# Will this change to a Trainium2 kernel pass its check?

The kernel runs 3 model parts in a row (gemma, jetmoe, whisper) on the 8 cores of one Trainium2 chip. It is written with Tile and Bass and kept as a source tree under src/, which a build step joins into one file. The check builds it, runs it in the instruction-level simulator with the race detector on, and compares the outputs with a reference. The source before the change passes.

## The change

~~~diff
--- a/src/jetmoe/plan.py
+++ b/src/jetmoe/plan.py
@@ -42,7 +42,7 @@
 DOWN_BANKS = ((0, 3), (3, 3), (6, 2), (8, 2), (10, 3), (13, 3))
 CUT_BANKS = ({DVE: 0, ACT: 1}, {DVE: 2, ACT: 3}, {DVE: 4}, {ACT: 5})
 TURN_BANKS = ((6, 7), (0, 1), (2, 3), (4, 5))
-SUM_BANKS = ({DVE: 2, ACT: 3}, {DVE: 6, ACT: 7}, {ACT: 0}, {ACT: 1})
-LATE_BANKS = (0, 1)
+SUM_BANKS = ({DVE: 2, ACT: 3}, {DVE: 6, ACT: 7}, {ACT: 6}, {ACT: 7})
+LATE_BANKS = (6, 7)
 LATE, KEPT = ("own", "small", "y_recv_last", "y_send_last"), ("near", "next", "own_last")
 
--- a/src/whisper/body.py
+++ b/src/whisper/body.py
@@ -24,7 +24,7 @@
     play(k, order, STAGES, background=k.bg)
 def first_residual(k):
     k.res1 = residual(k, k.xb, 4, 0, "x1")
-    o_projection(k, lambda: play_units(k, "K21 T30"), lambda: play_units(k, "T31"))
+    o_projection(k, lambda: play_units(k, "K40 T50"), lambda: play_units(k, "T51"))
 def second_residual(k):
     k.res2 = residual(k, k.x1f, 5, 2, "x2", more=6)
 def load_middle(k, n):
@@ -50,13 +50,14 @@
 def self_attention(k, finish):
     k.nc.scalar.preload_act_table_set("natural_log_exp_and_others")
     k.lnA, out = feature_columns(k, "tokens", k.rowsA, "lnA", "lnA", F32, NK)
+    play_units(k, "k_bias T00 T01 T10 K00 T11 K01 K10 K11 settle")
     ln1_normalize(k)
     out()
     next_loads(k)
-    keep_warm(k, 5, 4)
-    ln1_transpose(k)
     finish()
     keep_warm(k, 2, 4)
+    ln1_transpose(k)
+    keep_warm(k, 4, 4)
     constants(k)
     qkv_bias(k)
     out = residual_columns(k)
@@ -66,22 +67,21 @@
     more_constants(k)
     evacuate_qk(k)
     order = """
-        swap_c project:2 turn T00 T01 scores:0 scores:1 take_v k_bias K00a K01a warm:2:0 softmax:0 softmax:1
-        turn_p:0:1 warm:1:0 mix:0:1 gather_O K00b turn_c T10 scores:2 T11 softmax:2 K01b T20 turn_p:2 warm:1:4
-        mix:2 gather_C
+        swap_c project:2 turn T20 T21 scores:0 scores:1 take_v M0 softmax:0 softmax:1 K20 turn_p:0:1 warm:1:0 mix:0:1
+        gather_O T30 turn_c T31 scores:2 K21 softmax:2 K30 K31 turn_p:2 warm:1:4 mix:2 gather_C
     """
     play_units(k, order)
 def keys(k):
     k.vn = k.tile("w_out", "vn", [128, NF, 320])
     k.late = late_weights(k)
     order = """
-        row_tables late_constants K10 K11 T21 load_middle:0 M0 own K20 residual1 norms K30 load_middle:1
-        T40 K31 fold_cq
+        row_tables late_constants M2 load_middle:0 T40 T41 own residual1 norms load_middle:1 K41 fold_cq
     """
     play_units(k, order)
     k.bg.loads += k.late
+    k.bg.rate = 2
     order = """
-        T41 M2 spread_cq K40 swap_k:0:4 T50 T51 K41 cross_q K50- K51- M4- v_bias- swap_cq q_tiles settle swap_k:4:6
+        K50 spread_cq swap_k:0:4 K51 M4 cross_q v_bias- swap_cq q_tiles settle swap_k:4:6
     """
     play_units(k, order)
     k.kv_banks[:] = KV_BANKS[1]
--- a/src/whisper/loads.py
+++ b/src/whisper/loads.py
@@ -44,15 +44,15 @@
     mid = ins["w_o"][:, :].rearrange("(i r) c -> i r c", r=320)[:, 128:192].rearrange("i (s q) c -> i s (q c)", q=2)
     w_o = [Load([k.w_oO], [(k.w_oO[:, 0::2], wo[0:128]), (k.w_oO[:, 1::2], wo[192:320])])]
     w_o += [load(k.w_oC, mid, k.w_oC[:].rearrange("p q c -> p (q c)"))]
-    k.stream.section("ld_whisper", [*qkv, mem(0), *halves(k.w_ck, wck), mem(1)], in_flight=lambda i: 1)
-    k.next_loads = [*w_o, mem(2), mem(3)]
-    k.middle_loads = [[mem(4), mem(5)], halves(k.w_cv, wcv)]
+    k.stream.section("ld_whisper", [mem(0), *halves(k.w_ck, wck), mem(1), *qkv, mem(2)])
+    k.next_loads = [mem(3), *w_o, mem(4), mem(5)]
+    k.middle_loads = [[], halves(k.w_cv, wcv)]
 def next_loads(k):
     k.stream.section("ld_whisper2", k.next_loads, after=k.mark["x"], in_flight=lambda i: IN_FLIGHT)
 def late_weights(k):
     ins = k.ins
     k.w_cq = k.tile("w_cq", "w_cq", [P, NK, CW])
-    k.middle_loads[0].insert(1, load(k.w_cq, runs(ins["w_cq"][:, :])))
+    k.middle_loads[0].append(load(k.w_cq, runs(ins["w_cq"][:, :])))
     k.w_coO = k.tile("w_out", "w_coO", [P, N_CORES, CW])
     k.w_coC = k.tile("w_out", "w_coC", [64, 4, CW])
     wco = ins["w_co"][:, :].rearrange("(i r) c -> r i c", r=320)
~~~

## Review

No result has been printed yet. The change moves loads, PSUM bank tables and the order of units in src/whisper/body.py. This read asks how body.py sequences self_attention and keys before the change.

~~~text
$ cat -n src/whisper/body.py | sed -n '1,80p'
1	from src.common.exchange import open_exchange
2	from src.common.hw import F32
3	from src.common.order import play
4	from src.common.products import keep_warm
5	from src.common.vectors import feature_columns
6	from src.whisper.columns import residual, residual_columns
7	from src.whisper.config import NF, NK
8	from src.whisper.cross_attn import (
9	    co_projection, cross_mix, cross_norm, cross_out, cross_scores, cross_softmax, cross_spread, cross_transpose,
10	    gather_cmix,
11	)
12	from src.whisper.cross_kv import kv_units, swap_k, swap_v
13	from src.whisper.cross_q import cross_q, cross_q_tiles, cross_qc_tile, fold_cq, spread_cq, swap_cq
14	from src.whisper.loads import first_loads, first_vectors, late_weights, next_loads, small_loads
15	from src.whisper.mlp import exchange_partials, final_residual, fold_up, gather_output, mlp, reduce_columns
16	from src.whisper.plan import KV_BANKS
17	from src.whisper.self_attn import (
18	    evacuate_qk, evacuate_v, gather_mixC, gather_mixO, ln1_normalize, ln1_transpose, o_projection, project_qkv,
19	    self_mix, self_mix_transpose, self_scores, self_softmax, self_transposes, self_transposes_c, swap_c,
20	)
21	from src.whisper.vectors import constants, late_constants, mask, more_constants, qkv_bias, row_tables
22	SENDS = 20
23	def play_units(k, order):
24	    play(k, order, STAGES, background=k.bg)
25	def first_residual(k):
26	    k.res1 = residual(k, k.xb, 4, 0, "x1")
27	    o_projection(k, lambda: play_units(k, "K21 T30"), lambda: play_units(k, "T31"))
28	def second_residual(k):
29	    k.res2 = residual(k, k.x1f, 5, 2, "x2", more=6)
30	def load_middle(k, n):
31	    k.stream.behind(k.middle_loads[n], k.bg.last)
32	def settle_units(k):
33	    k.bg.settle()
34	STAGES = dict(
35	    warm=keep_warm, more_constants=more_constants, row_tables=row_tables, late_constants=late_constants,
36	    swap_c=swap_c, project=project_qkv, take_v=evacuate_v, turn=self_transposes, turn_c=self_transposes_c,
37	    scores=self_scores, softmax=self_softmax, turn_p=self_mix_transpose, mix=self_mix, gather_O=gather_mixO,
38	    gather_C=gather_mixC, residual1=first_residual, residual2=second_residual, load_middle=load_middle,
39	    settle=settle_units, fold_cq=fold_cq, spread_cq=spread_cq, cross_q=cross_q, swap_cq=swap_cq, swap_k=swap_k,
40	    q_tiles=cross_q_tiles, qc_tile=cross_qc_tile, swap_v=swap_v, cross_scores=cross_scores,
41	    cross_softmax=cross_softmax, norm=cross_norm, turn_cross=cross_transpose, spread_norm=cross_spread,
42	)
43	def first_stages(k):
44	    first_vectors(k)
45	    small_loads(k)
46	def connect(k):
47	    received = k.received_tiles()
48	    k.ex = open_exchange(k, received, SENDS, 1, "b", patient=False)
49	    k.seen = [t for t in received if t is not k.OUT]
50	def self_attention(k, finish):
51	    k.nc.scalar.preload_act_table_set("natural_log_exp_and_others")
52	    k.lnA, out = feature_columns(k, "tokens", k.rowsA, "lnA", "lnA", F32, NK)
53	    ln1_normalize(k)
54	    out()
55	    next_loads(k)
56	    keep_warm(k, 5, 4)
57	    ln1_transpose(k)
58	    finish()
59	    keep_warm(k, 2, 4)
60	    constants(k)
61	    qkv_bias(k)
62	    out = residual_columns(k)
63	    project_qkv(k, 0)
64	    project_qkv(k, 1)
65	    out()
66	    more_constants(k)
67	    evacuate_qk(k)
68	    order = """
69	        swap_c project:2 turn T00 T01 scores:0 scores:1 take_v k_bias K00a K01a warm:2:0 softmax:0 softmax:1
70	        turn_p:0:1 warm:1:0 mix:0:1 gather_O K00b turn_c T10 scores:2 T11 softmax:2 K01b T20 turn_p:2 warm:1:4
71	        mix:2 gather_C
72	    """
73	    play_units(k, order)
74	def keys(k):
75	    k.vn = k.tile("w_out", "vn", [128, NF, 320])
76	    k.late = late_weights(k)
77	    order = """
78	        row_tables late_constants K10 K11 T21 load_middle:0 M0 own K20 residual1 norms K30 load_middle:1
79	        T40 K31 fold_cq
80	    """
~~~

The lines showed the order of units and that K and T units come from kv_units in src/whisper/cross_kv.py. This read asks how those units use banks and tiles.

~~~text
$ cat -n src/whisper/cross_kv.py | sed -n '1,80p'
1	from src.common.hw import ACT, ALU, BF16, DVE, F32, P, ts
2	from src.common.order import Background
3	from src.common.products import accumulate, combine, take, take_shifted, transpose_all
4	from src.common.vectors import feature_blocks
5	from src.whisper.config import HF, NF, NK
6	from src.whisper.plan import KV_BANKS
7	from src.whisper.vectors import vector_units
8	def frames(f):
9	    return slice(P * f, P * f + P)
10	def transposes(k, f, half):
11	    def unit():
12	        ps = k.psum("memT", [P, 5, P], BF16, half)
13	        mem = feature_blocks(k.mem[f][:], NK)[:, ts(half, 5), :]
14	        last = transpose_all(k.nc, k.c.ident[:], [(ps[:, a, :], mem[:, a, :]) for a in range(5)])
15	        dst = k.memT[:, 5 * half : 5 * half + 5, frames(f)]
16	        return last, lambda: take(k.nc, (DVE, ACT)[half], dst, ps[:])
17	    return unit
18	def k_heads(k, f, n, bank):
19	    cell = {}
20	    dst, bias = k.kn[:, HF * n + P * f : HF * n + P * f + P], k.b_ckf[:, n : n + 1]
21	    cols = slice(192 * n, 192 * n + 128)
22	    def multiply(half):
23	        pairs = [(k.w_ck[half][:, a, cols], k.memT[:, 5 * half + a, frames(f)]) for a in range(5)]
24	        return accumulate(k.nc, cell["ps"][:], pairs, start=half == 0, stop=half == 1)
25	    def first():
26	        cell["ps"] = k.psum(bank(), [P, P])
27	        return multiply(0), None
28	    def second():
29	        last, ps = multiply(1), cell["ps"]
30	        return last, lambda: take_shifted(k.nc, (DVE, ACT)[n], dst, ps[:], bias)
31	    def whole():
32	        first()
33	        return second()
34	    return first, second, whole
35	def k_middle(k, f, bank):
36	    def unit():
37	        ps = k.psum(bank(), [P, P])
38	        for a in range(NK):
39	            for b in range(2):
40	                k.nc.tensor.matmul(
41	                    ps[64 * b : 64 * b + 64, :], lhsT=k.w_ck[a // 5][:, a % 5, 128:192],
42	                    rhs=k.memT[:, a, frames(f + b)], start=a == 0, stop=a == NK - 1,
43	                )
44	        def out():
45	            for b in range(2):
46	                rows = slice(64 * b, 64 * b + 64)
47	                take_shifted(k.nc, ACT, k.kco[0:64, frames(f + b)], ps[rows, :], k.b_ckf[rows, 2:3])
48	        return None, out
49	    return unit
50	def v_frames(k, f, bank):
51	    cell = {}
52	    def multiply(half):
53	        pairs = [(k.memT[:, a, frames(f)], k.w_cv[a // 5][:, a % 5, :]) for a in range(5 * half, 5 * half + 5)]
54	        return accumulate(k.nc, cell["ps"][:], pairs, start=half == 0, stop=half == 1)
55	    def first():
56	        cell["ps"] = k.psum(bank(), [P, 320])
57	        return multiply(0), None
58	    def second():
59	        last, ps = multiply(1), cell["ps"]
60	        return last, lambda: combine(k.nc, k.vn[:, f, :], ps[:], k.b_cvb[:], ALU.add)
61	    return first, second
62	def kv_units(k):
63	    k.kco = k.tile("vectors", "kco", [P, HF])
64	    k.b_ckf = k.tile("vectors", "b_ckf", [P, 3], F32)
65	    k.kv_banks = list(KV_BANKS[0])
66	    def bank():
67	        k.kv_banks.append(k.kv_banks.pop(0))
68	        return k.kv_banks[-1]
69	    units = dict(zip(("k_bias", "norms", "own", "v_bias"), vector_units(k, bank)))
70	    for f in range(NF):
71	        v = v_frames(k, f, bank)
72	        for n in range(2):
73	            units[f"T{f}{n}"] = transposes(k, f, n)
74	            for part, unit in zip(("a", "b", ""), k_heads(k, f, n, bank)):
75	                units[f"K{f}{n}{part}"] = unit
76	            units[f"V{f}{n}"] = v[n]
77	        if f % 2 == 0:
78	            units[f"M{f}"] = k_middle(k, f, bank)
79	    return Background(k.stream, units, reads)
80	def reads(name):
~~~

The diff showed a changed first stream section in src/whisper/loads.py without in_flight. This read asks which tiles the loads fill and in what order before the change.

~~~text
$ cat -n src/whisper/loads.py | sed -n '1,80p'
1	from src.common.hw import N_CORES, P
2	from src.common.stream import Load, load, load_in_steps
3	from src.common.vectors import row, runs, tiles_of
4	from src.whisper.config import CW, D, HF, IN_FLIGHT, NK, NM, UP
5	def first_vectors(k):
6	    ins = k.ins
7	    k.rowsA = k.tile("vectors", "rowsA", [2, D])
8	    k.b_qkv = k.tile("vectors", "b_qkv", [1, 3, CW])
9	    k.b_ck = k.tile("vectors", "b_ck_row", [1, 320])
10	    pieces = [(k.rowsA[n : n + 1], row(ins[s][:])) for n, s in enumerate(("g_a", "b_a"))]
11	    pieces += [(k.b_qkv[:, n], row(ins["b_" + s][:])) for n, s in enumerate("qkv")]
12	    k.stream.aside(*pieces, (k.b_ck[:], row(ins["b_ck"][:])))
13	def small_loads(k):
14	    ins = k.ins
15	    k.rowsB = k.tile("vectors", "rowsB", [4, D])
16	    k.rowsO = k.tile("vectors", "rowsO", [3, CW])
17	    k.b_cv = k.tile("vectors", "b_cv_row", [1, 320])
18	    k.b_cq = k.tile("vectors", "b_cq_row", [1, CW])
19	    k.b_up = k.tile("vectors", "b_up_row", [1, UP])
20	    rows = [(k.rowsB[n : n + 1], row(ins[s][:])) for n, s in enumerate(("g_c", "b_c", "g_m", "b_m"))]
21	    loads = [Load([k.rowsB], rows)]
22	    rest = [(k.rowsO[n : n + 1], row(ins[s][:])) for n, s in enumerate(("b_o", "b_co", "b_down"))]
23	    rest += [(k.b_cv[:], row(ins["b_cv"][:])), (k.b_cq[:], row(ins["b_cq"][:])), (k.b_up[:], row(ins["b_up"][:]))]
24	    k.stream.section("small", [*loads, Load([k.rowsO, k.b_cv, k.b_cq, k.b_up], rest)])
25	def first_loads(k):
26	    ins, tile = k.ins, k.tile
27	    k.w_qkv = [tile(region, "w_" + n, [P, NK, CW]) for n, region in (("q", "memT"), ("k", "memT"), ("v", "w_v"))]
28	    k.w_oC = tile("w_v", "w_oC", [P, 2, CW])
29	    k.mem = [tile("frames", f"mem{f}", [P, D]) for f in range(3)]
30	    k.w_ck = [tile("frames", f"w_ck{n}", [P, 5, 320]) for n in range(2)]
31	    k.kn = tile("frames", "kn", [P, 2 * HF])
32	    k.memT = tile("memT", "memT", [P, NK, HF])
33	    k.w_cv = [tile("w_cv", f"w_cv{n}", [P, 5, 320]) for n in range(2)]
34	    k.mem += [tile("memT", "mem3", [P, D])] + [tile("frames_last", f"mem{f}", [P, D]) for f in (4, 5)]
35	    k.w_oO = tile("frames_last", "w_oO", [P, N_CORES, CW])
36	    memr = tiles_of(ins["mem"][:, :])
37	    wck, wcv = runs(ins["w_ck"][:, :]), runs(ins["w_cv"][:, :])
38	    wo = ins["w_o"][:, :].rearrange("(i r) c -> r i c", r=320)
39	    def mem(f):
40	        return load(k.mem[f], memr[:, f])
41	    def halves(tiles, src):
42	        return [load(t, src[:, 5 * n : 5 * n + 5]) for n, t in enumerate(tiles)]
43	    qkv = [load(w, runs(ins["w_" + s][:, :])) for w, s in zip(k.w_qkv, "qkv")]
44	    mid = ins["w_o"][:, :].rearrange("(i r) c -> i r c", r=320)[:, 128:192].rearrange("i (s q) c -> i s (q c)", q=2)
45	    w_o = [Load([k.w_oO], [(k.w_oO[:, 0::2], wo[0:128]), (k.w_oO[:, 1::2], wo[192:320])])]
46	    w_o += [load(k.w_oC, mid, k.w_oC[:].rearrange("p q c -> p (q c)"))]
47	    k.stream.section("ld_whisper", [*qkv, mem(0), *halves(k.w_ck, wck), mem(1)], in_flight=lambda i: 1)
48	    k.next_loads = [*w_o, mem(2), mem(3)]
49	    k.middle_loads = [[mem(4), mem(5)], halves(k.w_cv, wcv)]
50	def next_loads(k):
51	    k.stream.section("ld_whisper2", k.next_loads, after=k.mark["x"], in_flight=lambda i: IN_FLIGHT)
52	def late_weights(k):
53	    ins = k.ins
54	    k.w_cq = k.tile("w_cq", "w_cq", [P, NK, CW])
55	    k.middle_loads[0].insert(1, load(k.w_cq, runs(ins["w_cq"][:, :])))
56	    k.w_coO = k.tile("w_out", "w_coO", [P, N_CORES, CW])
57	    k.w_coC = k.tile("w_out", "w_coC", [64, 4, CW])
58	    wco = ins["w_co"][:, :].rearrange("(i r) c -> r i c", r=320)
59	    k.w_up = k.tile("w_out", "w_up_sb", [P, NK, UP])
60	    k.w_down = k.tile("w_down", "w_down_sb", [P, NM, D])
61	    wd = runs(ins["w_down"][:, :])
62	    co = [(k.w_coO[:, 0::2], wco[0:128]), (k.w_coO[:, 1::2], wco[192:320]), (k.w_coC[:], wco[128:192])]
63	    up = load_in_steps(k.w_up, runs(ins["w_up"][:, :]), 1)
64	    halves = [(m, slice(lo, lo + 640)) for m in range(NM) for lo in (0, 640)]
65	    down = [(k.w_down[:, m, at], wd[:, m, at]) for m, at in halves]
66	    return [Load([], [piece]) for piece in [*co, *up.pieces, *down]]
~~~

Loads showed w_q, w_k, memT and mem3 in one region named memT, while T00 would now come before project_qkv. This read asks how src/whisper/plan.py places these tiles and which banks KV_BANKS names.

~~~text
$ cat -n src/whisper/plan.py | sed -n '1,80p'
1	from src.common.arena import SLOT, area
2	REGIONS = dict(
3	    frames=area("D3"),
4	    memT=area("H0"),
5	    w_cv=area("D2", SLOT, 6400),
6	    frames_last=area("D0", 4768, SLOT),
7	    w_v=area("D2", 0, 3840),
8	    more=area("D2", 3840, 4352),
9	    vectors=area("F", 0, 11264),
10	    w_cq=area("H2", 19520, 3200),
11	    w_out=area("H1"),
12	    w_down=area("C", 0, 12800),
13	    probs=area("D1"),
14	    far=area("F G", 13920, 10656),
15	    near=area("A B", 0, 5120),
16	    tokens=area("H2", 0, 19520),
17	    x1=area("C", 12800, 5184),
18	    x2=area("D0", 4768 + SLOT, 5472),
19	)
20	BANKS = dict(
21	    lnA=5, hT=7, hT_act=5, b_qkv=2, x_columns=3, qk=6, v=7, qkT=5, qkcT=7, scores=(6, 5, 7), pT=6, mix=5,
22	    x_new=(5, 6), gram=7,
23	    memT=(0, 1), cq_rows=0, cq_spread=5, cq=7, cqT=7, cqcT=5,
24	    cross_scores=(0, 3), cross_pT=(0, 1, 3, 4), norm=0, cross_mix=(2, 5),
25	    up_rows=4, up=(0, 1, 2, 3, 4), down=(7, 5, 0), token_row=6, x_rows=7, reduced=4,
26	)
27	KV_BANKS = ([2, 3, 4], [6, 7])
~~~

Units run through play and Background of src/common/order.py. This read asks how play orders matmuls and evacuations, what the minus sign and settle do, and what rate and loads change.

~~~text
$ cat -n src/common/order.py | sed -n '1,80p'
1	def run(steps, count=None):
2	    while count is None or count > 0:
3	        try:
4	            next(steps)
5	        except StopIteration:
6	            return
7	        if count is not None:
8	            count -= 1
9	def play(k, order, stages, steps=(), background=None):
10	    for word in order.split():
11	        name, *args = word.rstrip("*-").split(":")
12	        if name in steps:
13	            run(steps[name], None if word.endswith("*") else 1)
14	        elif background is not None and name in background.units:
15	            background.unit(name, load=not word.endswith("-"))
16	        else:
17	            stages[name](k, *(int(arg) if arg.isdigit() else arg for arg in args))
18	class Background:
19	    def __init__(self, stream, units, reads):
20	        self.stream, self.units, self.reads = stream, units, reads
21	        self.evacuate, self.pending, self.last = None, None, None
22	        self.loads, self.rate = [], 1
23	    def unit(self, name, load=True):
24	        assert self.pending not in self.reads(name), (self.pending, name)
25	        last, evacuate = self.units.pop(name)()
26	        self.settle()
27	        self.evacuate, self.pending, self.last = evacuate, name, last or self.last
28	        if self.loads and load:
29	            self.stream.behind(self.loads[: self.rate], self.last)
30	            del self.loads[: self.rate]
31	    def settle(self):
32	        if self.evacuate:
33	            self.evacuate()
34	        self.evacuate, self.pending = None, None
~~~

whisper/plan.py named areas through src/common/arena.py. This read asks how areas, SLOT and tiles are laid out so that overlaps between memT, w_q, w_k and mem3 can be computed.

~~~text
$ cat -n src/common/arena.py | sed -n '1,80p'
1	from math import prod
2	from src.common.hw import BANK, BF16, BYTES, F32
3	SBUF_BYTES = 212832
4	GRAIN = 32
5	SLOT = 8192
6	AREAS = dict(
7	    constants=2080,
8	    A=4576,
9	    B=3840,
10	    C=17984,
11	    D0=18432,
12	    D1=18432,
13	    D2=18432,
14	    D3=18432,
15	    E=9216,
16	    F=18432,
17	    G=9216,
18	    H0=24576,
19	    H1=24576,
20	    H2=24576,
21	)
22	def area(names, at=0, size=None):
23	    order, names = list(AREAS), names.split()
24	    first = order.index(names[0])
25	    assert order[first : first + len(names)] == names, names
26	    whole = sum(AREAS[name] for name in names)
27	    size = whole - at if size is None else size
28	    assert at + size <= whole, (names, at, size)
29	    return sum(AREAS[name] for name in order[:first]) + at, size
30	assert sum(AREAS.values()) <= SBUF_BYTES
31	class Arena:
32	    def __init__(self, sbuf, psum):
33	        self.sbuf, self.psum = sbuf, psum
34	        self.live = []
35	        self.held = {}
36	        self.banks = 0
37	    def place(self, owner, lo, hi, name, shape, dtype):
38	        for a, b, other, tile in self.live:
39	            assert hi <= a or b <= lo, f"{owner} {name} [{lo}, {hi}) would land on {other} {tile} [{a}, {b})"
40	        self.live.append((lo, hi, owner, name))
41	        return self.sbuf.tile(list(shape), dtype, name=f"{owner[0]}_{name}", offset=lo)
42	    def release(self, owner):
43	        self.live = [one for one in self.live if one[2] != owner]
44	    def bank(self, bank, shape, dtype, name):
45	        n = -(-prod(shape[1:]) * BYTES[dtype] // BANK)
46	        taken = self.held.keys() & set(range(bank, bank + n))
47	        assert not taken, f"{name} on banks {taken}, which {self.held} hold"
48	        self.banks += 1
49	        return self.psum.tile(list(shape), dtype, name=f"{name}_{self.banks}", offset=bank * BANK)
50	class Map:
51	    def __init__(self, arena, layer, regions, banks=()):
52	        self.arena, self.layer, self.regions, self.banks = arena, layer, regions, dict(banks)
53	        self.used = dict.fromkeys(regions, 0)
54	    def tile(self, region, name, shape, dtype=BF16):
55	        (base, size), at = self.regions[region], self.used[region]
56	        n = (prod(shape[1:]) * BYTES[dtype] + GRAIN - 1) // GRAIN * GRAIN
57	        assert at + n <= size, f"{self.layer} {region} is full at {name}: {at} + {n} > {size}"
58	        self.used[region] = at + n
59	        return self.arena.place((self.layer, region), base + at, base + at + n, name, shape, dtype)
60	    def free(self, *regions):
61	        for region in regions:
62	            self.used[region] = 0
63	            self.arena.release((self.layer, region))
64	    def close(self):
65	        self.free(*self.regions)
66	        self.let_go()
67	    def hold(self, banks, shape, dtype=F32):
68	        tiles = [self.arena.bank(bank, shape, dtype, f"{self.layer}_held") for bank in banks]
69	        self.arena.held |= dict.fromkeys(banks, self.layer)
70	        return tiles
71	    def let_go(self, *banks):
72	        for bank in banks or [bank for bank, layer in self.arena.held.items() if layer == self.layer]:
73	            del self.arena.held[bank]
74	    def bank(self, use, shape, dtype=F32, turn=0):
75	        banks = self.banks[use] if isinstance(use, str) else use
76	        bank = banks if isinstance(banks, int) else banks[turn % len(banks)]
77	        return self.arena.bank(bank, shape, dtype, f"{self.layer}_{use if isinstance(use, str) else 'bank'}")
~~~

The regions and banks are checked by live ranges and held banks in arena.py. The unit k_bias now comes before constants in self_attention. This read asks what src/whisper/vectors.py defines for k_bias, constants, row_tables and late_constants.

~~~text
$ cat -n src/whisper/vectors.py | sed -n '1,80p'
1	import concourse.bass as bass
2	from src.common.constants import mask_later, where
3	from src.common.hw import ACT, ALU, AX, BF16, DVE, F32, P
4	from src.common.products import product, take
5	from src.common.vectors import feature_columns, spread
6	from src.whisper.config import CW, NA, NB, NK, T, TC
7	def mask(k):
8	    pool, k.mask = k.nc.gpsimd, k.tile("tokens", "mask", [T, T])
9	    pool.memset(k.mask[:], 0.0)
10	    mask_later(pool, k.mask[:])
11	def constants(k):
12	    nc = k.nc
13	    k.second = k.tile("tokens", "second", [1, 2])
14	    nc.vector.memset(k.second[:, 0:1], 0.0)
15	    nc.vector.memset(k.second[:, 1:2], 1.0)
16	    k.QA, k.QB, k.QC = (k.tile("tokens", n, [P, 120]) for n in ("QA", "QB", "QC"))
17	    for t in (k.QA, k.QB, k.QC):
18	        nc.vector.memset(t[:], 0.0)
19	def more_constants(k):
20	    k.every16 = k.tile("tokens", "every16", [P, 16])
21	    with k.nc.allow_low_precision("sums of one 1 and zeros"):
22	        k.nc.vector.tensor_reduce(
23	            out=k.every16[:], in_=k.c.ident[:].rearrange("p (r s) -> p s r", s=16), axis=AX, op=ALU.add
24	        )
25	def late_constants(k):
26	    for t in (k.kco, k.kcr):
27	        k.nc.gpsimd.memset(t[64:128, :], 0.0)
28	    k.mark["cleared"] = k.nc.gpsimd.memset(k.OUT[:], 0.0)
29	def row_tables(k):
30	    pool = k.nc.gpsimd
31	    k.sel = k.tile("tokens", "sel", [120, 2, P])
32	    k.tok = k.tile("tokens", "tok", [120, 2, T])
33	    k.tokC = k.tile("tokens", "tokC", [120, TC])
34	    pool.memset(k.sel[:], 1.0)
35	    pool.memset(k.tok[:], 0.0)
36	    pool.memset(k.tokC[:], 0.0)
37	    for j, n in enumerate((NA, NB)):
38	        where(pool, k.sel[:, j, 0:64], ALU.is_ge, 0.0, n - 1, -1, 0)
39	        where(pool, k.sel[:, j, 64:128], ALU.is_ge, 0.0, -n, 1, 0)
40	        cols = k.tok[:, j, 0:NA] if j == 0 else k.tok[:, j, NA:T]
41	        where(pool, cols, ALU.not_equal, 1.0, 0, 1, -1)
42	        where(pool, cols, ALU.not_equal, 1.0, -n, 1, -1)
43	    where(pool, k.tokC[:], ALU.not_equal, 1.0, -2 * NB, 1, -1)
44	def qkv_bias(k):
45	    ps = spread(k, k.b_qkv[:], "b_qkv", n=T)
46	    k.b_qkvb = k.tile("tokens", "b_qkv_bc", [T, 3, CW])
47	    take(k.nc, ACT, k.b_qkvb[:], ps[:])
48	def own_columns(k, m):
49	    return bass.ds(k.col0 + m, CW // 2, 2)
50	def vector_units(k, bank):
51	    nc, ident = k.nc, k.c.ident
52	    def k_bias():
53	        ps = k.psum(bank(), [P, 3])
54	        one = k.c.ones[0:1, 0:1]
55	        for n in range(2):
56	            product(nc, ps[:, n : n + 1], k.b_ck[:, 192 * n : 192 * n + 128], one)
57	        for lo in (0, 64):
58	            product(nc, ps[lo : lo + 64, 2:3], k.b_ck[:, 128:192], one)
59	        return None, lambda: take(nc, DVE, k.b_ckf[:], ps[:])
60	    def norms():
61	        k.lnB, out = feature_columns(k, "tokens", k.rowsB, "lnB", bank(), BF16, NK)
62	        return None, out
63	    def own():
64	        ps = k.psum(bank(), [80, 2, 7])
65	        for m in range(2):
66	            product(nc, ps[:, m, 0:4], k.rowsB[:, own_columns(k, m)], ident[:4, :4])
67	            product(nc, ps[:, m, 4:7], k.rowsO[:, m::2], ident[:3, :3])
68	        k.own = k.tile("tokens", "own", [80, 2, 7], F32)
69	        return None, lambda: take(nc, DVE, k.own[:], ps[:])
70	    def v_bias():
71	        ps = spread(k, k.b_cv[:], bank())
72	        k.b_cvb = k.tile("w_out", "b_cv_bc", [P, 320])
73	        return None, lambda: take(nc, ACT, k.b_cvb[:], ps[:])
74	    return k_bias, norms, own, v_bias
~~~

The bank tables are changed in jetmoe/plan.py. This grep asks where SUM_BANKS, hold and let_go are used in src.

~~~text
$ grep -rnE 'SUM_BANKS|LATE_BANKS|CUT_BANKS|TURN_BANKS|DOWN_BANKS|\.hold\(|let_go|\bLATE\b|KEPT|\.psum\(|\.bank\(' src
src/jetmoe/down.py:6:from src.jetmoe.plan import CUT_BANKS, DOWN_BANKS, TURN_BANKS
src/jetmoe/down.py:9:    return Sums(k.bank, DOWN_BANKS, CAP, STRIDE)
src/jetmoe/down.py:31:    if which not in CUT_BANKS[g]:
src/jetmoe/down.py:33:    b, sums = CUT_BANKS[g][which], down_sums(k)
src/jetmoe/down.py:34:    at, n = DOWN_BANKS[b]
src/jetmoe/down.py:43:    nc.tensor.wait_ge(p.cut[g], len(CUT_BANKS[g]))
src/jetmoe/down.py:44:    if g and TURN_BANKS[g] == TURN_BANKS[g - 1]:
src/jetmoe/down.py:46:    for u, b in enumerate(TURN_BANKS[g]):
src/jetmoe/down.py:56:    src, dst = k.bank[TURN_BANKS[g][u]][:].bitcast(BF16)[:, 0 : n * P], k.y_send[i][:, u, at : at + n * P]
src/jetmoe/body.py:16:from src.jetmoe.plan import LATE
src/jetmoe/body.py:144:    k.map.let_go()
src/jetmoe/body.py:145:    k.free(*LATE)
src/jetmoe/layer.py:23:        self.bank = self.map.hold(range(N_BANKS), [P, 512])
src/jetmoe/route.py:36:    ps = k.psum("route", [P, 512])
src/jetmoe/plan.py:42:DOWN_BANKS = ((0, 3), (3, 3), (6, 2), (8, 2), (10, 3), (13, 3))
src/jetmoe/plan.py:43:CUT_BANKS = ({DVE: 0, ACT: 1}, {DVE: 2, ACT: 3}, {DVE: 4}, {ACT: 5})
src/jetmoe/plan.py:44:TURN_BANKS = ((6, 7), (0, 1), (2, 3), (4, 5))
src/jetmoe/plan.py:45:SUM_BANKS = ({DVE: 2, ACT: 3}, {DVE: 6, ACT: 7}, {ACT: 0}, {ACT: 1})
src/jetmoe/plan.py:46:LATE_BANKS = (0, 1)
src/jetmoe/plan.py:47:LATE, KEPT = ("own", "small", "y_recv_last", "y_send_last"), ("near", "next", "own_last")
src/jetmoe/combine.py:6:from src.jetmoe.plan import SUM_BANKS
src/jetmoe/combine.py:10:    width, (_, at) = GROUPS[g][1] * P // len(SUM_BANKS[g]), in_batch(g)
src/jetmoe/combine.py:11:    for n, (which, b) in enumerate(SUM_BANKS[g].items()):
src/whisper/cross_attn.py:11:    s = k.psum("cross_scores", [120, 3, 512], turn=j)
src/whisper/cross_attn.py:45:    so = k.psum("norm", [P, T + TC])
src/whisper/cross_attn.py:54:        k.oT, k.oC = k.psum("cross_mix", [P, T]), k.psum("cross_mix", [64, TC], turn=1)
src/whisper/cross_q.py:9:    rows = k.psum("cq_rows", [2, CW])
src/whisper/cross_q.py:20:    ps = k.psum("cq_spread", [T, 2, CW])
src/whisper/cross_q.py:26:    ps = k.psum("cq", [T, CW])
src/whisper/cross_q.py:46:    ptc = k.psum("cqcT", [64, TC])
src/whisper/cross_kv.py:12:        ps = k.psum("memT", [P, 5, P], BF16, half)
src/whisper/cross_kv.py:26:        cell["ps"] = k.psum(bank(), [P, P])
src/whisper/cross_kv.py:37:        ps = k.psum(bank(), [P, P])
src/whisper/cross_kv.py:56:        cell["ps"] = k.psum(bank(), [P, 320])
src/whisper/mlp.py:11:        k.upgb_ps = k.psum("up_rows", [P, NM, 2])
src/whisper/mlp.py:20:    ups = [k.psum("up", [P, T], turn=m) for m in range(NM)]
src/whisper/mlp.py:21:    dn = [k.psum("down", [P, hi - lo, T], turn=b) for b, (lo, hi) in enumerate(PARTS)]
src/whisper/mlp.py:62:    pt = k.psum("x_rows", [T, 2, 80])
src/whisper/mlp.py:96:    ps = k.psum("reduced", [T, CW])
src/whisper/vectors.py:53:        ps = k.psum(bank(), [P, 3])
(76 lines in all)
~~~

The lines showed let_go at body.py line 144. This read asks what stands around it, to the end of src/jetmoe/body.py.

~~~text
$ cat -n src/jetmoe/body.py | sed -n '128,185p'
128	        finish_batch(k, i)
129	        hand_on(k, i)
130	    between()
131	    for g in BATCHES[LAST]:
132	        start_sums(k, g)
133	    k.rows[LAST] = send_rows(k, LAST)
134	    k.ex_root.meet(*k.finished)
135	    k.ex.settle()
136	    overflow_check(k)
137	    collect(k, AHEAD)
138	def finish_batch(k, i):
139	    k.ex.arrive(k.rows[i])
140	    for g in BATCHES[i]:
141	        finish_sums(k, g)
142	def finish_last(k):
143	    finish_batch(k, LAST)
144	    k.map.let_go()
145	    k.free(*LATE)
~~~

The lines showed between() placed before start_sums of LAST. The unit own is still pending when residual1 starts. This read asks whether src/whisper/columns.py reads k.own.

~~~text
$ cat -n src/whisper/columns.py | sed -n '1,70p'
1	from src.common.hw import ALU, DVE, F32
2	from src.common.norms import rsqrt_by_exp, sum_of_parts, variance_of_sums
3	from src.common.products import combine, scaled_sum, take, take_scaled, take_shifted, turned
4	from src.whisper.config import D, EPS, T
5	from src.whisper.vectors import own_columns
6	def residual_columns(k):
7	    ps = turned(k, "x_columns", [k.x[:, own_columns(k, m)] for m in range(2)])
8	    k.xb = k.tile("tokens", "xb", [80, 2, T], F32)
9	    return lambda: take(k.nc, DVE, k.xb[:], ps[:])
10	def residual(k, res, bias, gain, name, more=None):
11	    nc, own = k.nc, lambda m, n: k.own[:, m, n : n + 1]
12	    scaled = k.tile(name, name + "_g", [80, 2, T], F32)
13	    for m in range(2):
14	        take_shifted(nc, DVE, res[:, m, :], res[:, m, :], own(m, bias))
15	        take_scaled(nc, DVE, scaled[:, m, :], res[:, m, :], own(m, gain))
16	    final = res
17	    if more is not None:
18	        final = k.tile(name, name + "_final", [80, 2, T], F32)
19	        for m in range(2):
20	            take_shifted(nc, DVE, final[:, m, :], res[:, m, :], own(m, more))
21	    return res, scaled, k.own[:, :, gain], final
22	def project_columns(k, tiles, split, res, name, X, ST, waiting, meanwhile):
23	    nc, tile = k.nc, k.tile
24	    full_res, scaled, gain, final_res = res
25	    yps = [k.psum("x_new", [80, T], turn=m) for m in range(2)]
26	    half = tile(name, name + "h", [80, 2, T])
27	    order = [(m, n) for m in range(2) for n in range(split)]
28	    order += [(m, n) for m in range(2) for n in range(split, len(tiles))]
29	    for m, n in order:
30	        if (m, n) == (0, split):
31	            waiting()
32	        w, act = tiles[n]
33	        nc.tensor.matmul(yps[m][:], lhsT=w[:, m::2], rhs=act, start=n == 0, stop=n == len(tiles) - 1)
34	    for m in range(2):
35	        scaled_sum(nc, half[:, m, :], yps[m][:], gain[:, m : m + 1], scaled[:, m, :])
36	    gather_x(k, half, X)
37	    raw = tile(name, name + "r", [80, 2, T])
38	    for m in range(2):
39	        combine(nc, raw[:, m, :], yps[m][:], full_res[:, m, :], ALU.add)
40	    meanwhile()
41	    gr = k.psum("gram", [T, T + 1])
42	    for m in range(2):
43	        fl = dict(stop=m == 1, skip_group_check=True)
44	        nc.tensor.matmul(gr[:, 0:T], lhsT=raw[:, m, :], rhs=raw[:, m, :], start=m == 0, **fl)
45	        nc.tensor.matmul(gr[:, T : T + 1], lhsT=raw[:, m, :], rhs=k.c.ones[0:80, 0:1], start=False, **fl)
46	    st, junk = tile(name, name + "_st", [T, 2], F32), tile(name, name + "_junk", [T, T], F32)
47	    scaled_sum(nc, junk[:], gr[:, 0:T], 1.0 / D, k.c.ident32[:T, :T], op=ALU.mult, accum_out=st[:, 1:2])
48	    take_scaled(nc, DVE, st[:, 0:1], gr[:, T : T + 1], -1.0 / D)
49	    k.ex.gather(ST[:], st[:])
50	    k.mark[name + "s"] = k.ex.last_trigger
51	    full = tile(name, name + "f", [80, 2, T], F32)
52	    for m in range(2):
53	        combine(nc, full[:, m, :], yps[m][:], final_res[:, m, :], ALU.add)
54	    return full
55	def gather_x(k, half, dst):
56	    k.ex.everyone(
57	        dst[:].rearrange("p (a m) t -> p a (m t)", m=2), half[:].rearrange("q m t -> q (m t)"),
58	        "R (s a) f -> S (R s) a f", sizes=dict(s=16, a=5),
59	    )
60	def token_sums(k, ST, name):
61	    st = k.tile("tokens", name + "_tot", [T, 4], F32)
62	    sum_of_parts(k.nc, st[:, 0:2], ST[:])
63	    return st, st[:, 0:1]
64	def token_variance(k, st):
65	    minus_mean, mean_square, mean, variance = (st[:, n : n + 1] for n in range(4))
66	    variance_of_sums(k.nc, minus_mean, mean_square, mean, variance, EPS)
67	    return variance
68	def token_stats(k, ST, name):
69	    st, minus_mean = token_sums(k, ST, name)
70	    rstd = k.tile("tokens", name + "_rstd", [T, 1], F32)
~~~

columns.py lines 14 and 15 read k.own inside residual, and vectors.py line 69 defers the write of k.own. This grep asks where LATE_BANKS, KEPT and let_go are used.

~~~text
$ grep -rnE 'LATE_BANKS|KEPT|let_go|finish_last|start_sums|finish_sums|\bAHEAD\b|BATCHES =|token_path|def between|recompute_dense' src
src/jetmoe/body.py:6:from src.jetmoe.combine import collect, finish_sums, hand_on, send_rows, start_sums
src/jetmoe/body.py:8:    AHEAD, BATCHES, BLOCKS_BEFORE, COMPLETE, DOWN, E, LAST, ND, N_GROUPS, N_PIECES, SEND_BEHIND, SENDS, TB,
src/jetmoe/body.py:15:from src.jetmoe.overflow import recompute_dense
src/jetmoe/body.py:117:        recompute_dense(k)
src/jetmoe/body.py:123:    k.rows = {i: send_rows(k, i) for i in AHEAD}
src/jetmoe/body.py:125:    for i in AHEAD:
src/jetmoe/body.py:127:            start_sums(k, g)
src/jetmoe/body.py:132:        start_sums(k, g)
src/jetmoe/body.py:137:    collect(k, AHEAD)
src/jetmoe/body.py:141:        finish_sums(k, g)
src/jetmoe/body.py:142:def finish_last(k):
src/jetmoe/body.py:144:    k.map.let_go()
src/jetmoe/config.py:28:BATCHES = ((0,), (1,), (2, 3))
src/jetmoe/config.py:29:AHEAD, LAST = (0, 1), 2
src/jetmoe/overflow.py:7:from src.jetmoe.combine import own_rows, own_terms, start_sums
src/jetmoe/overflow.py:9:    AHEAD, BATCHES, CAP, D, E, EPS, LAST, ND, NF, OWN, ROWS, T, TB, WIN, batch_columns,
src/jetmoe/overflow.py:35:def recompute_dense(k):
src/jetmoe/overflow.py:121:    for i in AHEAD:
src/jetmoe/overflow.py:131:        start_sums(k, g, own_rows)
src/jetmoe/plan.py:46:LATE_BANKS = (0, 1)
src/jetmoe/plan.py:47:LATE, KEPT = ("own", "small", "y_recv_last", "y_send_last"), ("near", "next", "own_last")
src/jetmoe/combine.py:17:def start_sums(k, g, terms_of=own_terms):
src/jetmoe/combine.py:22:def finish_sums(k, g):
src/whisper/body.py:123:def token_path(k, finish, collect, stores):
src/schedule.py:9:from src.jetmoe.config import AHEAD, D as MOE_WIDTH, LAST, TB
src/schedule.py:13:from src.jetmoe.plan import KEPT, LATE, LATE_BANKS
src/schedule.py:48:        moe.map.let_go(*(bank for bank in range(N_BANKS) if bank not in LATE_BANKS))
src/schedule.py:49:        moe.free(*(region for region in moe.map.regions if region not in (*LATE, *KEPT)))
src/schedule.py:50:        whisper_body.token_path(
src/schedule.py:51:            text, lambda: jetmoe_body.finish_last(moe), lambda: collect(moe, (LAST,)),
src/schedule.py:52:            (lambda: store_moe(moe, AHEAD), lambda: store_moe(moe, (LAST,))),
src/schedule.py:58:    def between(n):
src/schedule.py:68:    def between(t):
src/common/arena.py:66:        self.let_go()
src/common/arena.py:71:    def let_go(self, *banks):
~~~

The list showed batch 1 as group 1 and LAST as groups 2 and 3. No line shown so far tells how a read of a tile before its first write is treated. This grep asks where lib/concourse speaks of uninitialized or unwritten reads.

~~~text
$ grep -rnE '[Uu]ninit|unwritten|never written|before (it is|being) written|read before|no writer|without (a )?(prior )?write' lib/concourse
(library or docs, not printed)
~~~

The grep pointed to bass_interp_rust.pyi line 462, on a check that is on by default and can be switched off: while it is on, a read raises if it meets bytes that were not last written through the tensor it reads. schedule.py lines 48 to 52 run token_path after non-late banks are released.

## Verdict

1. The change moves K, T and M units earlier, reorders loads and moves JetMoE's late sums to banks 6 and 7.
2. Banks: groups 0 and 1 finish before LAST starts (jetmoe/body.py 125 to 132). Before finish, the units use banks 0 to 4 and lnA bank 5; hT in bank 7 follows finish.
3. SBUF: memT follows w_q and w_k in its region (loads.py 27, 32), without overlap.
4. Late loads: three loading units at rate 2 issue six, as six at rate 1 did.
5. The risk that weighs most is own. Its unit writes k.own only in a deferred evacuation (vectors.py 68 to 69), which Background emits when the next unit settles (order.py 23 to 34). Before, K20 stood between own and residual1 and settled it.
6. Now residual1 follows own directly. first_residual calls residual before o_projection plays K40 (body.py 26 to 27), and columns.py 14 to 15 read k.own on DVE. The write comes later, with K40. The tile is new and unwritten; by bass_interp_rust.pyi 462 such a read raises while the check described there is on, as it is by default, so the outcome is likely a bad read.

Forecast: bad read.

## The check

~~~text
tile_stack_gemma_jetmoe_whisper_b.py: 50 modules, 3210 lines
E   concourse.bass_interp.WorkerFailure: Worker process crashed during simulation: 3 (exit code 1), 5 (exit code 1), 6 (exit code 1), 8 (exit code 1)
E   Worker 3 raised RuntimeError: Attempt to read data for sbuf tensor whisper_own_9154 (id: 352) accessed memory that's potentially conflicting with
E     - jetmoe_sg_4796 (debug: Some(OpDebugInfo(OpDebugInfoData { op_name: None, tensorizer_id: None, filename: Some("tile_stack_gemma_jetmoe_whisper_b.py"), lineno: Some(69), bass_funcname: Some("common_arena__Arena.place"), kernel_name: Some("test_tile_stack_gemma_jetmoe_whisper_b:timed_kernel"), 
E    [len(self.mem_ids) = 394]
E   caused by RuntimeError: in instruction I-9157: OpDebugInfo(OpDebugInfoData { op_name: None, tensorizer_id: None, filename: Some("tile_stack_gemma_jetmoe_whisper_b.py"), lineno: Some(571), bass_funcname: Some("common_products__take_shifted"), kernel_name: Some("test_tile_stack_gemma_jetmoe_whisper_b:timed_kernel"), 
E   (The other workers' errors are in this exception's `raised`, and on stderr.)
1 failed
~~~

## Finding the cause

The check reported a read of whisper_own through take_shifted that found bytes of jetmoe_sg. This grep asks which line of the changed src/whisper/body.py plays own and residual1, and which lines bear settle.

~~~text
$ grep -rnE 'own residual1|settle|K40 T50' src/whisper/body.py
27:    o_projection(k, lambda: play_units(k, "K40 T50"), lambda: play_units(k, "T51"))
32:def settle_units(k):
33:    k.bg.settle()
39:    settle=settle_units, fold_cq=fold_cq, spread_cq=spread_cq, cross_q=cross_q, swap_cq=swap_cq, swap_k=swap_k,
53:    play_units(k, "k_bias T00 T01 T10 K00 T11 K01 K10 K11 settle")
78:        row_tables late_constants M2 load_middle:0 T40 T41 own residual1 norms load_middle:1 K41 fold_cq
84:        K50 spread_cq swap_k:0:4 K51 M4 cross_q v_bias- swap_cq q_tiles settle swap_k:4:6
92:        V00 V01 V10 V11 settle swap_v:0:2 cross_scores:0 qc_tile cross_softmax:0
93:        V20 V21 settle swap_v:2:3 cross_scores:1 cross_softmax:1
98:        V30 V31 settle swap_v:3:4 V40- V41- settle swap_v:4:5 norm:0 V50- V51- settle swap_v:5:6
119:    k.ex.settle()
~~~

Line 78 of src/whisper/body.py plays own and residual1 with no unit or settle between, so the deferred write of k.own is still held back. Does a settle between the two let the check pass?

The message names a read of whisper_own that finds bytes of jetmoe_sg, in take_shifted. Unit own in src/whisper/vectors.py (lines 63 to 69) creates k.own and returns the DVE copy into it as a deferred evacuation. Background.unit in src/common/order.py emits that copy when the next unit is played, or at settle. residual in src/whisper/columns.py line 14 reads k.own through take_shifted. Before the change K20 stood between own and residual1 and emitted the copy. Line 78 of src/whisper/body.py now places residual1 directly behind own, and the next unit, K40, is played inside o_projection after residual. The read is therefore emitted ahead of the write and meets the old JetMoE bytes of that memory.

~~~diff
--- a/src/whisper/body.py
+++ b/src/whisper/body.py
@@ -75,7 +75,7 @@
     k.vn = k.tile("w_out", "vn", [128, NF, 320])
     k.late = late_weights(k)
     order = """
-        row_tables late_constants M2 load_middle:0 T40 T41 own residual1 norms load_middle:1 K41 fold_cq
+        row_tables late_constants M2 load_middle:0 T40 T41 own settle residual1 norms load_middle:1 K41 fold_cq
     """
     play_units(k, order)
     k.bg.loads += k.late
~~~

The copy into k.own is emitted before residual reads it, so the error about whisper_own should disappear. K40 then finds no pending unit, which its assertion permits. The check likely passes, although slot waits of the earlier transposes were not traced completely.

~~~text
tile_stack_gemma_jetmoe_whisper_b.py: 50 modules, 3210 lines
Relative error of output 0 in the simulator: 8.000e-03
Relative error of output 1 in the simulator: 9.049e-03
Relative error of output 2 in the simulator: 1.021e-02
1 passed
~~~

## Why

In src/whisper/vectors.py the unit own allocates k.own but hands back the DVE copy into it as a deferred evacuation. Background.unit in src/common/order.py emits that copy when the next unit is played, or Background.settle does. The change put residual1 directly behind own in src/whisper/body.py. residual (src/whisper/columns.py, line 14) reads k.own through take_shifted, while the next unit, K40, is played later, inside o_projection. The read was thus emitted ahead of the copy, and worker 3 reported a read of whisper_own potentially conflicting with jetmoe_sg. With the single word settle added between own and residual1, the check passed with the rest of the change kept.

Reading k.own in residual1 held where K20 or a settle between own and residual1 emitted the pending copy, and failed where neither stood there.

Read before the verdict: src/whisper/body.py:1-80, src/whisper/cross_kv.py:1-80, src/whisper/loads.py:1-80, src/whisper/plan.py:1-80, src/common/order.py:1-80, src/common/arena.py:1-80, src/whisper/vectors.py:1-80, src/jetmoe/body.py:128-185, src/whisper/columns.py:1-70.
